# Will this change to a Trainium2 kernel pass its check?

The kernel runs 4 model parts in a row (lintf, samvit, mingru, tinystar) on the 8 cores of one Trainium2 chip. It is written with Tile and Bass and kept as a source tree under src/, which a build step joins into one file. The check builds it, runs it in the instruction-level simulator with the race detector on, and compares the outputs with a reference. The source before the change passes.

## The change

~~~diff
--- a/src/common/consts.py
+++ b/src/common/consts.py
@@ -9,6 +9,7 @@
     ("const", "flag_state", [P, 1], F32),
     ("const", "flag_k", [P, 1], F32),
     ("const", "flag_sums", [P, 1], F32),
+    ("const", "flag_normed", [P, 1], F32),
     ("const", "flag_z", [P, 1], F32),
 ]
 def make(k, s):
--- a/src/common/norm.py
+++ b/src/common/norm.py
@@ -13,11 +13,9 @@
     if who == "act":
         return s.act.activation(out, in_, ACT.Identity, bias=b, scale=g, after=after)
     return s.dve.tensor_scalar(out, in_, g, b, OP.mult, OP.add, after=after)
-def feature_norm(k, s, tag, x, xb, h, kts, width, eps, gain, shift, banks, after, idle=(0, 0, 0)):
+def squares(k, s, tag, x, xb, kts, width, shift, banks, after, idle=(0, 0, 0)):
     _, nd, n = x.shape
-    nk = len(kts)
-    sq, t, rstd = k.t[f"{tag}_sq"], k.t[f"{tag}_t"], k.t[f"{tag}_rstd"]
-    src, m = x, after[0]
+    sq, src, m = k.t[f"{tag}_sq"], x, after[0]
     if shift is not None:
         tot = bank(k, banks[0], [P, n])
         m = mm.chain(s.pe, ((tot, k.t["ones"][:], xb[:, kt, :]) for kt in kts), after=[after[1]])
@@ -29,13 +27,21 @@
     var = bank(k, banks[1], [P, n])
     m = mm.chain(s.pe, ((var, k.t["ones"][:], sq[:, kt, :]) for kt in kts), after=[m], last=[sq])
     mm.idle(k, s, idle[1], idle[2])
+    return centred, m
+def normalize(k, s, tag, x, h, kts, width, eps, gain, shift, banks, after=(None, None)):
+    _, nd, n = x.shape
+    nk = len(kts)
+    t, rstd, src = k.t[f"{tag}_t"], k.t[f"{tag}_rstd"], x if shift is None else k.t[f"{tag}_c"][:]
     for lo, hi in ((0, nd), (nd, nk)):
         if hi > lo:
-            g = s.dve.tensor_tensor(t[:, lo:hi, :], src[:, kts[lo] : kts[lo] + hi - lo, :], vectors.spread(k, gain, lo, hi, n), OP.mult, after=[centred])
-    m = inverse_root(k, s, rstd[:], var, 1.0 / width, eps, [m], last=[k.banks[banks[1]]])
+            g = s.dve.tensor_tensor(t[:, lo:hi, :], src[:, kts[lo] : kts[lo] + hi - lo, :], vectors.spread(k, gain, lo, hi, n), OP.mult, after=[after[0]])
+    m = inverse_root(k, s, rstd[:], bank(k, banks[1], [P, n]), 1.0 / width, eps, [after[1]], last=[k.banks[banks[1]]])
     out = h if shift is None else t
-    m = s.dve.tensor_tensor(out[:, 0:nk, :], t[:, 0:nk, :], spread(rstd[:], nk, n), OP.mult, after=[m, g])
+    m = s.dve.tensor_tensor(out[:, 0:nk, :], t[:, 0:nk, :], spread(rstd[:], nk, n), OP.mult, after=[g, m])
     if shift is not None:
         m = s.dve.tensor_tensor(h[:, 0:nk, :], t[:, 0:nk, :], vectors.spread(k, shift, 0, nk, n), OP.add, after=[m])
     return [m] * nk
+def feature_norm(k, s, tag, x, xb, h, kts, width, eps, gain, shift, banks, after, idle=(0, 0, 0)):
+    marks = squares(k, s, tag, x, xb, kts, width, shift, banks, after, idle)
+    return normalize(k, s, tag, x, h, kts, width, eps, gain, shift, banks, marks)
 
--- a/src/lintf/second.py
+++ b/src/lintf/second.py
@@ -18,6 +18,14 @@
     ready = norm.feature_norm(k, s, "lin", x2[:], x2b[:], k.t["lin_hn"], range(KT), WIDTH, EPS, "lintf_g_m", "lintf_b_m", b["norm"], (xf, xb), idle)
     s.holds(x2, x2b, *(k.t["lin_" + n] for n in ("sq", "c", "t", "rstd", "hn")), k.t["ones"], k.t[EPS], k.t["cols_lintf"])
     return ready
+def norm_piece(k, s, half, first):
+    b, x2, n = plan.REST[half], k.t["lin_x2"], "lin"
+    if first:
+        norm.squares(k, s, n, x2[:], k.t["lin_x2b"][:], range(KT), WIDTH, "lintf_b_m", b["norm"], (None, None))
+        s.holds(x2, k.t["lin_x2b"], k.t["lin_sq"], k.t["lin_c"], k.t["ones"], k.banks[b["norm"][1]])
+    else:
+        norm.normalize(k, s, n, x2[:], k.t["lin_hn"], range(KT), WIDTH, EPS, "lintf_g_m", "lintf_b_m", b["norm"])
+        s.holds(*(k.t["lin_" + n] for n in ("c", "t", "rstd", "hn")), k.t[EPS], k.t["cols_lintf"])
 def up(k, s, ring, ready=(None,) * KT):
     h, hid = k.t["lin_hn"], k.t["lin_hid"]
     w = mm.column_blocks([k.w["lin_up0"], k.w["lin_up1"]], 8)
--- a/src/schedule.py
+++ b/src/schedule.py
@@ -27,7 +27,7 @@
 from src.tinystar import second as tin_second
 SLOTS = 16
 FLAT = "p a b -> p (a b)"
-ORDER = [*range(16), 0, 6, 7, 8, 9, 10, 11, 12, 13, 1, 2]
+ORDER = [*range(16), 6, 7, 8, 9, 1, 10, 11, 12, 13, 0, 2]
 PLANS = (consts.PLAN, vectors.PLAN, lin_plan.TENSORS, sam_plan.TENSORS, min_plan.TENSORS, tin_plan.TENSORS)
 def run(tc, ins, outs):
     with ExitStack() as es:
@@ -77,9 +77,9 @@
 def first_half_output(k):
     with section(k, "lin_output0") as s:
         lin_second.output(k, s, 0, None)
-def first_half_norm(k):
+def first_half_norm(k, first):
     with section(k, "lin_norm0") as s:
-        lin_second.normed(k, s, 0, None, None)
+        lin_second.norm_piece(k, s, 0, first)
 def first_half_mlp(k):
     with section(k, "lin_mlp0") as s:
         ring = Ring(*lin_plan.REST[0]["ring"])
@@ -114,45 +114,49 @@
         sam_second.up(k, s, "o")
     with section(k, "min_gain") as s:
         stats.fold_gain(k, s, vectors.columns(k, s, "mingru", 0))
+    with section(k, "tin_pair_keys") as s:
+        tin_keys.pair_keys(k, s)
     with section(k, "sam_sums") as s:
         s.raises(k.t["flag_sums"], s.act)
         sam_second.sums(k, s)
     exchange.pair_swap(k, "sums", [(k.t["sam_recv"][:], k.t["sam_send"][:])])
-    take(2, "flag_sums")
+    take(3, "flag_sums")
     with section(k, "sam_own") as s:
         sam_second.own(k, s)
     first_half_output(k)
-    with section(k, "tin_pair_keys") as s:
-        tin_keys.pair_keys(k, s)
+    first_half_norm(k, True)
     tables.use(k, "ln_exp")
 def mingru(k, take):
     with section(k, "sam_finish") as s:
-        stats.normed(k, s, sam_second.finish(k, s, 4))
+        sam_second.finish(k, s, 4)
+    exchange.all_gather(k, "x", k.t["min_x"][:], k.t["sam_y"][:, 0:4, :].rearrange(FLAT), "R p c -> S p R c")
+    with section(k, "min_stats") as s:
+        s.raises(k.t["flag_normed"], s.dve)
+        stats.normed(k, s, None)
     exchange.all_gather(k, "normed", k.t["min_h"][:], k.t["min_sh"][:].rearrange(FLAT), "R p c -> S p R c")
-    exchange.all_gather(k, "x", k.t["min_x"][:], k.t["sam_y"][:, 0:4, :].rearrange(FLAT), "R p c -> S p R c")
-    take(2, "min_h")
-    first_half_norm(k)
+    take(2, "flag_normed", pause=1.5)
+    first_half_norm(k, False)
     tables.use(k, "silu")
-    with section(k, "sam_rows") as s:
-        rows.to_rows(k, s, k.t["sam_y"], k.t["sam_rows"][:], sam_plan.ROWS)
-        s.holds(k.t["sam_y"], k.t["sam_rows"], k.t["ident"])
-    with section(k, "tin_cols") as s:
-        vectors.columns(k, s, "tinystar", 1)
     with section(k, "tin_turn") as s:
         tin_keys.turn(k, s, range(6))
+    with section(k, "tin_cols") as s:
+        vectors.columns(k, s, "tinystar", 4)
+    with section(k, "sam_rows") as s:
+        rows.to_rows(k, s, k.t["sam_y"], k.t["sam_rows"][:], sam_plan.ROWS, copy=s.dve.tensor_copy)
+        s.holds(k.t["sam_y"], k.t["sam_rows"], k.t["ident"])
     with section(k, "min_gates") as s:
         s.raises(k.t["flag_z"], s.dve)
         gates.run(k, s)
     tables.use(k, "gelu")
     exchange.all_to_all(k, "z", k.t["min_z"][:], k.t["min_zs"][:].rearrange(FLAT), "R p (S c) -> S p R c")
-    take(5, "flag_z", pause=1.5)
+    take(4, "flag_z")
     with section(k, "min_own") as s:
         own.run(k, s)
+    with section(k, "tin_pair_values") as s:
+        tin_keys.pair_values(k, s)
     first_half_mlp(k)
     outputs.send(k, "y1")
     outputs.send(k, "y0", 0)
-    with section(k, "tin_pair_values") as s:
-        tin_keys.pair_values(k, s)
     take(2)
     outputs.store(k, "y1")
     outputs.store(k, "y0")
--- a/src/setup.py
+++ b/src/setup.py
@@ -11,9 +11,10 @@
     for half in range(2):
         rows = k.ins["lintf_x"][ds(pid * 64 + half * 512, 64), :]
         k.sp.dma_start(out=k.t["lin_x"][half * 64 : half * 64 + 64, :], in_=rows)
-    take(2)
+    take(1)
+    vectors.load(k, "lintf", k.sp)
+    take(1)
     tables.use(k, "ln_exp")
-    vectors.load(k, "lintf", k.sp)
     sam_bias.load(k, k.sp)
     with section(k, "consts") as s:
         mm.idle(k, s, 18, 0, [consts.make(k, s)])
--- a/src/tinystar/keys.py
+++ b/src/tinystar/keys.py
@@ -15,18 +15,18 @@
     for name in ("q", "kn", "vn"):
         s.pool.memset(k.t["tin_" + name][:], 0.0)
     s.holds(m, *(k.t["tin_" + n] for n in ("q", "kn", "vn")))
-def pair_up(k, s, copy, name, slot):
+def pair_up(k, s, name, slot):
     main = k.w[name].rearrange("p (c a) (j e) -> p c a j e", a=2, e=64)
     dst = slot[:, 0:3840].rearrange("p (c j a e) -> p c j a e", c=PAIRS, j=MAIN, a=2)
     for a in range(2):
-        copy(dst[:, :, :, a, :], main[:, :, a])
+        s.dve.tensor_copy(dst[:, :, :, a, :], main[:, :, a])
     k.w[name + "2"], k.w[name + "2_tail"] = dst, slot[:, 3840:4608].rearrange("p (c e) -> p c e", c=PAIRS)
     s.holds(slot, k.slot_of[name])
     return k.w[name + "2_tail"]
 def pair_keys(k, s):
-    tail = pair_up(k, s, s.act.copy, "tin_k", k.slot_of["lin_wo"])
+    tail = pair_up(k, s, "tin_k", k.slot_of["lin_wk"])
     for a in (0, 64):
-        s.act.copy(tail[:, :, a : a + 64], k.w["tin_k_tail"])
+        s.dve.tensor_copy(tail[:, :, a : a + 64], k.w["tin_k_tail"])
 def turn(k, s, pairs):
     main, tail, kt, tt = k.w["tin_k2"], k.w["tin_k2_tail"], k.t["tin_kt"], k.t["tin_tt"]
     ring = Ring(*plan.TURN)
@@ -35,13 +35,13 @@
         ps = bank(k, b, [P, 6, P], BF)
         tiles = [(ps[:, j, :], main[:, c, j].rearrange("p a e -> p (a e)")) for j in range(MAIN)] + [(ps[:, MAIN, :], tail[:, c, :])]
         m = mm.transposes(s.pe, tiles, k.t["ident"][:], after=credit)
-        copy = (s.dve.tensor_copy, s.act.copy)[c % 2]
+        copy = (s.dve.tensor_copy, s.act.copy)[c % 3 == 1]
         copy(kt[:, c], ps[:, 0:MAIN], after=[m])
         ring.free(b, copy(tt[:, c], ps[:, MAIN]))
-    s.holds(kt, tt, k.t["ident"], k.slot_of["lin_wo"], *(k.banks[b] for b in plan.TURN))
+    s.holds(kt, tt, k.t["ident"], k.slot_of["lin_wk"], *(k.banks[b] for b in plan.TURN))
 def pair_values(k, s):
-    tail = pair_up(k, s, s.pool.tensor_copy, "tin_v", k.slot_of["tin_k"])
-    s.pool.memset(tail, 0.0)
+    tail = pair_up(k, s, "tin_v", k.slot_of["tin_k"])
+    m = s.dve.memset(tail, 0.0)
     for a in (0, 64):
-        s.pool.tensor_copy(tail[a : a + 64, :, a : a + 64], k.w["tin_v_tail"][a : a + 64])
+        s.dve.tensor_copy(tail[a : a + 64, :, a : a + 64], k.w["tin_v_tail"][a : a + 64], after=[m])
 
~~~

## Review

The diff splits feature_norm into squares and normalize, and src/lintf/second.py gains norm_piece, which passes None for marks that used to be carried across. What do normed, output and up in the hunk's file read and hold?

~~~text
$ cat -n src/lintf/second.py | sed -n '1,60p'
1	from src.common import gelu, mm, norm, project
2	from src.common.kit import OP, P
3	from src.lintf import plan
4	from src.lintf.config import EPS, HT, KT, N, WIDTH
5	def output(k, s, half, mixed):
6	    b = plan.REST[half]
7	    x, mix, x2, x2b = k.t["lin_x"], k.t["lin_mix"], k.t["lin_x2"], k.t["lin_x2b"]
8	    residual = lambda m: (x[:, m * P : (m + 1) * P], k.t["ident"][:, half * N : half * N + N])
9	    w = mm.column_blocks([k.w["lin_wo"]], KT)
10	    out, m = project.project(k, s, b["out"], w, lambda kt: mix[:, kt, :], KT, KT, N, "lintf_b_o", residual, ready=lambda kt: [mixed])
11	    mm.idle(k, s, half, b["norm"][0])
12	    xb, xf = project.split_sum(k, s, "lin", out, b["out"], [m])
13	    s.holds(x, mix, x2, x2b, k.t["ident"], k.t["vec_lintf"], k.slot_of["lin_wo"])
14	    return xf, xb
15	def normed(k, s, half, xf, xb):
16	    b, x2, x2b = plan.REST[half], k.t["lin_x2"], k.t["lin_x2b"]
17	    idle = (3 * half, 4 * half, b["ring"][0])
18	    ready = norm.feature_norm(k, s, "lin", x2[:], x2b[:], k.t["lin_hn"], range(KT), WIDTH, EPS, "lintf_g_m", "lintf_b_m", b["norm"], (xf, xb), idle)
19	    s.holds(x2, x2b, *(k.t["lin_" + n] for n in ("sq", "c", "t", "rstd", "hn")), k.t["ones"], k.t[EPS], k.t["cols_lintf"])
20	    return ready
21	def up(k, s, ring, ready=(None,) * KT):
22	    h, hid = k.t["lin_hn"], k.t["lin_hid"]
23	    w = mm.column_blocks([k.w["lin_up0"], k.w["lin_up1"]], 8)
24	    marks = gelu.up(k, s, ring, lambda kt: h[:, kt, :], ready, w, KT, HT, N, "lintf_b_mup", hid)
25	    s.holds(h, hid, k.t["ident"], k.t["vec_lintf"], k.slot_of["lin_up0"], k.slot_of["lin_up1"])
26	    return marks
27	def down(k, s, ring, half, xf=None, ready=(None,) * HT):
28	    hid, y = k.t["lin_hid"], k.t[f"lin_y{half}"]
29	    w = mm.row_blocks([k.w["lin_down0"], k.w["lin_down1"]], 8)
30	    for _, b, out, m in gelu.down(k, s, ring, hid, ready, w, HT, KT, N, "lintf_b_mdown"):
31	        m = ring.free(b, s.dve.tensor_tensor(y[:], out, k.t["lin_x2"][:], OP.add, after=[m, xf], last=[k.banks[b]]))
32	    s.holds(hid, y, k.t["lin_x2"], k.t["ident"], k.t["vec_lintf"], k.slot_of["lin_down0"], k.slot_of["lin_down1"])
33	    return m
~~~

Those lines showed that normed holds x2, x2b, sq, c, t, rstd and hn, while banks come from plan.REST[half]; norm_piece leaves the variance bank filled across sam_finish and min_stats. From that plan import: which bank numbers are b["norm"], b["out"] and b["ring"] for half 0, and where do the lin tensors lie?

~~~text
$ cat -n src/lintf/plan.py | sed -n '1,70p'
1	from src.common.kit import BF, F32, P
2	TENSORS = [
3	    ("even", "lin_x", [P, 512], BF),
4	    ("even", "lin_st", [P, 6], F32),
5	    ("even", "lin_mv", [P, 2], F32),
6	    ("even", "lin_rs", [P, 1], F32),
7	    ("even", "lin_xn", [P, 512], BF),
8	    ("even", "lin_h", [P, 4, P], BF),
9	    ("even", "lin_min", [P, 512], F32),
10	    ("even", "lin_k", [P, 512], BF),
11	    ("even", "lin_v", [P, 4, 129], BF),
12	    ("even", "lin_part", [P, 4, 65], BF),
13	    ("recv", "lin_parts", [P, 8, 260], BF),
14	    ("even", "lin_q", [P, 4, P], BF),
15	    ("even", "lin_sbd", [P, 4, P], BF),
16	    ("even", "lin_ksum", [P, 4, 1], F32),
17	    ("even", "lin_qk", [P, 4, 64], BF),
18	    ("even", "lin_r", [P, 4, 64], F32, "lin_xn"),
19	    ("even", "lin_mix", [P, 4, 64], BF),
20	    ("even", "lin_x2", [P, 4, 64], F32),
21	    ("even", "lin_x2b", [P, 4, 64], BF, "lin_xn"),
22	    ("even", "lin_sq", [P, 4, 64], BF),
23	    ("even", "lin_c", [P, 4, 64], F32, "lin_k"),
24	    ("even", "lin_t", [P, 4, 64], F32, "lin_v"),
25	    ("even", "lin_rstd", [P, 64], F32, "lin_part"),
26	    ("even", "lin_hn", [P, 4, 64], BF),
27	    ("even", "lin_hid", [P, 16, 64], BF, "lin_min"),
28	    ("even", "lin_y0", [P, 4, 64], BF),
29	    ("even", "lin_y1", [P, 4, 64], BF),
30	    ("even", "lin_rows1", [64, 512], BF, "lin_h"),
31	]
32	TP, COLS, K, V, STATE, Q, TOTAL = (0, 1, 4, 5), 7, 2, 3, (4, 5), 6, 7
33	REST = {
34	    1: dict(den=0, num=1, out=2, norm=(3, 4), ring=(7, 5, 6), rows=0),
35	    0: dict(den=0, num=1, out=2, norm=(3, 0), ring=(1, 2, 3), rows=0),
36	}
~~~

Those lines gave half 0 norm=(3, 0), out=2, ring=(1, 2, 3): the variance sits in bank 0, and lin_c lies in lin_k with lin_t in lin_v. The risks named so far are bank 0 reused before normalize reads it, and lost marks. From the schedule.py hunks: which sections and takes stand between lin_output0 and lin_norm0?

~~~text
$ cat -n src/schedule.py | sed -n '27,106p'
27	from src.tinystar import second as tin_second
28	SLOTS = 16
29	FLAT = "p a b -> p (a b)"
30	ORDER = [*range(16), 0, 6, 7, 8, 9, 10, 11, 12, 13, 1, 2]
31	PLANS = (consts.PLAN, vectors.PLAN, lin_plan.TENSORS, sam_plan.TENSORS, min_plan.TENSORS, tin_plan.TENSORS)
32	def run(tc, ins, outs):
33	    with ExitStack() as es:
34	        k = Kit(tc, ins, outs)
35	        es.enter_context(arena.placed(k, PLANS, SLOTS, min_plan.APART))
36	        k.gathers = outputs.gathers(k)
37	        es.enter_context(exchange.opened(k, k.gathers))
38	        es.enter_context(tc.manual_schedule())
39	        groups = [*lin_loads.loads(ins), *sam_loads.loads(ins), *min_loads.loads(ins), *tin_loads.loads(ins)]
40	        groups[14:14] = [tin_loads.past(ins, "k")]
41	        groups[17:17] = [tin_loads.past(ins, "v")]
42	        take = Stream(k, groups, ORDER).take
43	        setup.first(k, take)
44	        lintf(k, take)
45	        samvit(k, take)
46	        mingru(k, take)
47	        tinystar(k, take)
48	def lintf(k, take):
49	    with section(k, "lin_in") as s:
50	        s.raises(k.t["flag_state"], s.act, s.dve)
51	        state.run(k, s, norm_in.run(k, s, norm_in.stats(k, s)))
52	    exchange.all_gather(k, "state", k.t["lin_parts"][:], k.t["lin_part"][:].rearrange(FLAT), "R p c -> S p R c")
53	    take(7, "flag_state", pause=1.5)
54	    with section(k, "lin_q") as s:
55	        query.run(k, s)
56	    with section(k, "sam_bias_in") as s:
57	        sam_bias.prepare(k, s)
58	    vectors.load(k, "samvit", k.pool)
59	    vectors.load(k, "mingru", k.pool)
60	    setup.zeros(k)
61	    with section(k, "cols_lintf") as s:
62	        vectors.columns(k, s, "lintf", 2)
63	    k.filler = sam_bias.filler(k)
64	    with section(k, "lin_attend1") as s:
65	        x2 = lin_second.output(k, s, 1, mix.mixed(k, s, 1, mix.state(k, s)))
66	        ready = lin_second.normed(k, s, 1, *x2)
67	        tables.use(k, "gelu")
68	        ring = Ring(*lin_plan.REST[1]["ring"])
69	        sam_bias.collect(k, s, ring)
70	        lin_second.down(k, s, ring, 1, x2[0], lin_second.up(k, s, ring, ready))
71	    tables.use(k, "ln_exp")
72	    with section(k, "cols_samvit") as s:
73	        vectors.columns(k, s, "samvit", 3)
74	def first_half_mixed(k):
75	    with section(k, "lin_mixed0") as s:
76	        mix.mixed(k, s, 0)
77	def first_half_output(k):
78	    with section(k, "lin_output0") as s:
79	        lin_second.output(k, s, 0, None)
80	def first_half_norm(k):
81	    with section(k, "lin_norm0") as s:
82	        lin_second.normed(k, s, 0, None, None)
83	def first_half_mlp(k):
84	    with section(k, "lin_mlp0") as s:
85	        ring = Ring(*lin_plan.REST[0]["ring"])
86	        marks = lin_second.up(k, s, ring)
87	        tables.use(k, "ln_exp")
88	        m = lin_second.down(k, s, ring, 0, None, marks)
89	        rows.to_rows(k, s, k.t["lin_y0"], k.t["lin_rows0"][:], lin_plan.REST[0]["rows"], [m])
90	        s.holds(k.t["lin_rows0"])
91	def samvit(k, take):
92	    with section(k, "sam_norm") as s:
93	        project_in.normed(k, s)
94	    with section(k, "sam_k") as s:
95	        s.raises(k.t["flag_k"], s.act)
96	        project_in.keys(k, s)
97	    exchange.pair_swap(k, "k", [(k.t["sam_k"][:, 1], k.t["sam_k"][:, 0])])
98	    take(7, "flag_k")
99	    with section(k, "sam_v") as s:
100	        project_in.values(k, s)
101	    exchange.pair_swap(k, "v", [(k.t["sam_v"][64:128, :], k.t["sam_v"][0:64, :])])
102	    with section(k, "sam_q") as s:
103	        project_in.queries(k, s)
104	        rows.to_rows(k, s, k.t["lin_y1"], k.t["lin_rows1"][:], lin_plan.REST[1]["rows"])
105	        s.holds(k.t["lin_rows1"], k.t["lin_y1"])
106	    outputs.send(k, "y0", 1)
~~~

The later half of the same file holds the sections of the minGRU stage named in the diff. From those schedule.py hunks: in which order do sam_sums, sam_own, sam_finish, the takes and the TinyStar key sections stand before the change?

~~~text
$ cat -n src/schedule.py | sed -n '107,185p'
107	    vectors.load(k, "tinystar", k.pool)
108	    first_half_mixed(k)
109	    with section(k, "sam_attention") as s:
110	        sam_second.attend(k, s, sam_attention.run(k, s))
111	    exchange.pair_swap(k, "hidden_in", [(k.t["sam_hp"][:], k.t["sam_ho"][:])])
112	    tables.use(k, "gelu")
113	    with section(k, "sam_up_own") as s:
114	        sam_second.up(k, s, "o")
115	    with section(k, "min_gain") as s:
116	        stats.fold_gain(k, s, vectors.columns(k, s, "mingru", 0))
117	    with section(k, "sam_sums") as s:
118	        s.raises(k.t["flag_sums"], s.act)
119	        sam_second.sums(k, s)
120	    exchange.pair_swap(k, "sums", [(k.t["sam_recv"][:], k.t["sam_send"][:])])
121	    take(2, "flag_sums")
122	    with section(k, "sam_own") as s:
123	        sam_second.own(k, s)
124	    first_half_output(k)
125	    with section(k, "tin_pair_keys") as s:
126	        tin_keys.pair_keys(k, s)
127	    tables.use(k, "ln_exp")
128	def mingru(k, take):
129	    with section(k, "sam_finish") as s:
130	        stats.normed(k, s, sam_second.finish(k, s, 4))
131	    exchange.all_gather(k, "normed", k.t["min_h"][:], k.t["min_sh"][:].rearrange(FLAT), "R p c -> S p R c")
132	    exchange.all_gather(k, "x", k.t["min_x"][:], k.t["sam_y"][:, 0:4, :].rearrange(FLAT), "R p c -> S p R c")
133	    take(2, "min_h")
134	    first_half_norm(k)
135	    tables.use(k, "silu")
136	    with section(k, "sam_rows") as s:
137	        rows.to_rows(k, s, k.t["sam_y"], k.t["sam_rows"][:], sam_plan.ROWS)
138	        s.holds(k.t["sam_y"], k.t["sam_rows"], k.t["ident"])
139	    with section(k, "tin_cols") as s:
140	        vectors.columns(k, s, "tinystar", 1)
141	    with section(k, "tin_turn") as s:
142	        tin_keys.turn(k, s, range(6))
143	    with section(k, "min_gates") as s:
144	        s.raises(k.t["flag_z"], s.dve)
145	        gates.run(k, s)
146	    tables.use(k, "gelu")
147	    exchange.all_to_all(k, "z", k.t["min_z"][:], k.t["min_zs"][:].rearrange(FLAT), "R p (S c) -> S p R c")
148	    take(5, "flag_z", pause=1.5)
149	    with section(k, "min_own") as s:
150	        own.run(k, s)
151	    first_half_mlp(k)
152	    outputs.send(k, "y1")
153	    outputs.send(k, "y0", 0)
154	    with section(k, "tin_pair_values") as s:
155	        tin_keys.pair_values(k, s)
156	    take(2)
157	    outputs.store(k, "y1")
158	    outputs.store(k, "y0")
159	    with section(k, "min_attend") as s:
160	        min_second.attend(k, s)
161	    with section(k, "min_mlp") as s:
162	        min_second.mlp(k, s)
163	    tables.use(k, "ln_exp")
164	def tinystar(k, take):
165	    with section(k, "tin_attention") as s:
166	        ready = queries.normed(k, s)
167	        q = queries.spread_heads(k, s, ready)
168	        mk, mv = queries.new_key_value(k, s)
169	        p = tin_attention.probabilities(k, s, tin_attention.maxima(k, s, q, mk))
170	        tin_second.attend(k, s, tin_attention.values(k, s, p, mv))
171	    tables.use(k, "gelu")
172	    exchange.all_gather(k, "step", k.t["tin_hh"][:], k.t["tin_hn"][:].rearrange(FLAT), "R p c -> S p R c")
173	    with section(k, "min_rows") as s:
174	        rows.to_rows(k, s, k.t["min_y"], k.t["min_rows"][:], min_plan.ROWS)
175	        s.holds(k.t["min_y"], k.t["min_rows"], k.t["ident"])
176	    outputs.send(k, "y2")
177	    with section(k, "tin_mlp") as s:
178	        tin_second.mlp(k, s)
179	    exchange.all_to_all(k, "step_sums", k.t["tin_parts"][:], k.t["tin_part"][:].rearrange(FLAT), "R p (S c) -> S p R c")
180	    outputs.store(k, "y2")
181	    with section(k, "tin_finish") as s:
182	        m = tin_second.finish(k, s)
183	        for i, copy in enumerate((s.act.copy, s.dve.tensor_copy)):
184	            y, out = k.t["tin_y"][:, 3 * i : 3 * i + 3, :], k.t["tin_rows"][0:12, 384 * i : 384 * i + 384]
185	            rows.to_rows(k, s, y, out, tin_plan.ROWS[i], [m], copy)
~~~

Those lines placed lin_output0, tin_pair_keys, sam_finish, two all_gathers and take(2) before lin_norm0. The risks named so far are bank 0 overwritten by sam_finish, slots 1 and 9 reloaded earlier, tin_k2 over lin_wk, and "x" arriving before min_h. From lin_wk, flag names, banks and holds in the diff: where are slots, banks and flags used?

~~~text
$ grep -rnE 'lin_wk|def (holds|raises|section|idle|bank|columns|finish|all_gather|loads|past|split_sum|use)\b|class |k\.banks\b|\.banks =|TURN =|ROWS =|APART|slot_of =|flag_' src
src/outputs.py:19:def finish(k):
src/tinystar/queries.py:15:    mq = s.dve.tensor_scalar_mul(qs[:], out, SCALE, after=[m], last=[k.banks[plan.Q]])
src/tinystar/queries.py:24:    s.holds(h, qs, q, k.t["swap"], k.t["ident"], k.t["vec_tinystar"], k.slot_of["tin_wq"], k.banks[plan.SWAP])
src/tinystar/queries.py:30:    mk = s.act.copy(kn[:, 0:N], kp, after=[m], last=[k.banks[plan.KN]])
src/tinystar/plan.py:38:TURN = (1, 2)
src/tinystar/plan.py:44:MLP, SUM, ROWS = (7, 0, 1), 2, (3, 4)
src/tinystar/attention.py:37:    s.holds(m1, m2, m3, mx, d, k.banks[plan.MAX])
src/tinystar/attention.py:45:    s.holds(p, *(k.t["tin_" + n] for n in ("kt", "tt", "q", "kn", "masks")), *(k.banks[b] for b in plan.S))
src/tinystar/attention.py:68:    s.holds(vn, rinv, mix, tmp, p, k.t["ones"], k.t["swap"], k.slot_of["tin_k"], *(k.banks[b] for b in (plan.MIX, plan.ACROSS)))
src/tinystar/loads.py:6:def past(ins, c):
src/tinystar/loads.py:9:def loads(ins):
src/tinystar/keys.py:41:    s.holds(kt, tt, k.t["ident"], k.slot_of["lin_wo"], *(k.banks[b] for b in plan.TURN))
src/tinystar/second.py:24:        ring.free(b, next(copies)(dst, out.rearrange("p m (r c) -> p m r c", c=N), after=[m], last=[k.banks[b]]))
src/tinystar/second.py:26:def finish(k, s):
src/tinystar/second.py:31:    m = s.dve.tensor_tensor(y[:].rearrange("p a b -> p (a b)"), out, x2[:].rearrange("p a b -> p (a b)"), OP.add, after=[m], last=[k.banks[plan.SUM]])
src/samvit/project_in.py:13:    s.act.copy(k_all[:, 0], out, after=[m], last=[k.banks[plan.K], k_all])
src/samvit/project_in.py:22:        (s.dve.tensor_copy, s.act.copy)[g](v_all[0:N, at], out, after=[m], last=[k.banks[plan.V[g]], v_all])
src/samvit/project_in.py:29:    s.holds(h, q, k.t["ident"], k.t["vec_samvit"], k.slot_of["sam_wq"], k.banks[plan.Q])
src/samvit/bias.py:8:ROWS = SHIFTS * HEADS
src/samvit/bias.py:42:        ring.free(b, s.dve.tensor_copy(k.t["sam_pb"][:, 3 * g : 3 * g + 3, :], bank(k, b, [P, 3, P]), after=[m], last=[k.banks[b]]))
src/samvit/plan.py:44:MLP, ROWS = (4, 5, 6, 7, 1), 2
src/samvit/attention.py:17:        m = s.act.activation(p[:, j, :], out[:, i, :], ACT.Exp, bias=mx[:, j : j + 1], after=[m], last=[k.banks[plan.S[g]]] if i == PER - 1 else ())
src/samvit/attention.py:24:    return copy(pt[:, at, :], tp, after=[m], last=[k.banks[plan.PT[g]]])
src/samvit/attention.py:34:    m = s.dve.tensor_tensor(mix[:], out, rinv[:], OP.mult, after=[m, md], last=[k.banks[plan.MIX]])
src/samvit/loads.py:2:def loads(ins):
src/samvit/second.py:28:        s.act.copy(k.t["sam_send"][:, lo : lo + KT // 2, :], out, after=[m], last=[k.t["sam_send"], k.banks[b]])
src/samvit/second.py:32:        s.dve.tensor_tensor(k.t["sam_own"][:, at, :], out, k.t["sam_x2"][:, at, :], OP.add, after=[m], last=[k.banks[b]])
src/samvit/second.py:34:def finish(k, s, first):
src/schedule.py:35:        es.enter_context(arena.placed(k, PLANS, SLOTS, min_plan.APART))
src/schedule.py:50:        s.raises(k.t["flag_state"], s.act, s.dve)
src/schedule.py:53:    take(7, "flag_state", pause=1.5)
src/schedule.py:95:        s.raises(k.t["flag_k"], s.act)
src/schedule.py:98:    take(7, "flag_k")
src/schedule.py:118:        s.raises(k.t["flag_sums"], s.act)
src/schedule.py:121:    take(2, "flag_sums")
src/schedule.py:144:        s.raises(k.t["flag_z"], s.dve)
src/schedule.py:148:    take(5, "flag_z", pause=1.5)
src/common/mm.py:9:class Filler:
src/common/mm.py:21:def idle(k, s, n, b, after=()):
src/common/mm.py:23:    ones, out = k.t["ones"], k.banks[b]
(91 lines in all)
~~~

In that list TURN is banks 1 and 2, and samvit MLP is banks 4, 5, 6, 7 and 1; the rest of its lines were cut off. From src/samvit/second.py:34, the finish used in sam_finish: which banks does it write while bank 0 waits, and does it hold sam_y for the split-off min_stats?

~~~text
$ cat -n src/samvit/second.py | sed -n '1,60p'
1	from src.common import gelu, mm, norm, project
2	from src.common.kit import OP
3	from src.common.ring import Ring
4	from src.samvit import plan
5	from src.samvit.config import EPS, FOLD, HT, KT, N, WIDTH
6	def attend(k, s, mixed):
7	    y, mix, x2, x2b, h = (k.t[n] for n in ("lin_y1", "sam_mix", "sam_x2", "sam_x2b", "sam_ho"))
8	    residual = lambda m: (k.t["ident"][:], y[:, FOLD[m], :])
9	    w = mm.column_blocks([k.w["sam_wo"]], KT)
10	    out, m = project.project(k, s, plan.OUT, w, lambda kt: mix[:, kt, :], KT, KT, N, "samvit_b_o", residual, ready=lambda kt: [mixed])
11	    xb, xf = project.split_sum(k, s, "sam", out, plan.OUT, [m])
12	    idle = (3, 4, plan.MLP[0])
13	    norm.feature_norm(k, s, "sam", x2[:], x2b[:], h, range(KT), WIDTH, EPS, "samvit_g_m", "samvit_b_m", plan.NORM_M, (xf, xb), idle)
14	    s.holds(y, mix, x2, x2b, h, *(k.t["sam_" + n] for n in ("sq", "c", "t", "rstd")), k.slot_of["sam_wo"])
15	    s.holds(*(k.t[n] for n in ("ident", "ones", EPS, "vec_samvit", "cols_samvit")))
16	def up(k, s, who):
17	    h, hid = k.t["sam_h" + who], k.t["sam_hid" + who]
18	    w = mm.column_blocks([k.w["sam_up0"], k.w["sam_up1"]], 6)
19	    ring = Ring(*plan.UP[who])
20	    s.holds(h, hid, k.t["ident"], k.t["vec_samvit"], k.slot_of["sam_up0"], k.slot_of["sam_up1"])
21	    return gelu.up(k, s, ring, lambda kt: h[:, kt, :], [None] * KT, w, KT, HT, N, "samvit_b_up", hid, per=4)
22	def down(k, s, who, ready, bias=None):
23	    s.holds(k.t["sam_hid" + who], k.slot_of["sam_down0"], k.slot_of["sam_down1"])
24	    w = mm.row_blocks([k.w["sam_down0"], k.w["sam_down1"]], 6)
25	    return gelu.down(k, s, Ring(*plan.DOWN[who]), k.t["sam_hid" + who], ready, w, HT, KT, N, bias, parts=2)
26	def sums(k, s):
27	    for lo, b, out, m in down(k, s, "p", up(k, s, "p")):
28	        s.act.copy(k.t["sam_send"][:, lo : lo + KT // 2, :], out, after=[m], last=[k.t["sam_send"], k.banks[b]])
29	def own(k, s):
30	    for lo, b, out, m in down(k, s, "o", [None] * HT, "samvit_b_down"):
31	        at = slice(lo, lo + KT // 2)
32	        s.dve.tensor_tensor(k.t["sam_own"][:, at, :], out, k.t["sam_x2"][:, at, :], OP.add, after=[m], last=[k.banks[b]])
33	    s.holds(k.t["sam_own"], k.t["sam_x2"], k.t["ident"], k.t["vec_samvit"])
34	def finish(k, s, first):
35	    y, own, recv = k.t["sam_y"], k.t["sam_own"], k.t["sam_recv"]
36	    marks = [s.dve.tensor_tensor(y[:, at, :], own[:, at, :], recv[:, at, :], OP.add) for at in (slice(0, first), slice(first, KT))]
37	    s.holds(y, own, recv)
38	    return marks[0]
~~~

The diff moves stats.normed, whose lines have not been printed, from sam_finish to the new section min_stats and passes it None for the mark. From schedule.py:130: which banks and tiles does stats.normed touch, what does it hold, and what does it return or wait for?

~~~text
$ cat -n src/mingru/stats.py | sed -n '1,60p'
1	from src.common import mm, norm, vectors
2	from src.common.arena import bank
3	from src.common.kit import ACT, OP, P
4	from src.mingru import plan
5	from src.mingru.config import EPS, KT, WIDTH
6	def fold_gain(k, s, cols):
7	    w = k.w["min_w3"]
8	    for kt in range(KT):
9	        s.dve.tensor_scalar(w[:, kt], w[:, kt], vectors.column(k, "mingru_g_a", kt), None, OP.mult, after=[cols])
10	    s.dve.tensor_scalar(k.t["min_halfb"][:], vectors.column(k, "mingru_b_f"), 1.5, 0.5, OP.add, OP.mult)
11	    s.holds(k.slot_of["min_w3"], k.t["min_halfb"], k.t["cols_mingru"])
12	def normed(k, s, m):
13	    x, sq, rs, sh = k.t["sam_y"][:, 0:KT, :], k.t["min_ssq"], k.t["min_srs"], k.t["min_sh"]
14	    m = s.act.activation(sq[:], x, ACT.Square, after=[m])
15	    var = bank(k, plan.STATS, [P, 64])
16	    m = mm.chain(s.pe, ((var, k.t["ones"][:], sq[:, kt, :]) for kt in range(KT)), after=[m])
17	    m = norm.inverse_root(k, s, rs[:], var, 1.0 / WIDTH, EPS, [m], last=[k.banks[plan.STATS]])
18	    m = s.dve.tensor_tensor(sh[:], x, norm.spread(rs[:], KT, 64), OP.mult, after=[m])
19	    s.holds(k.t["sam_y"], sq, rs, sh, k.t["ones"], k.t[EPS])
20	    return m
~~~

The previous list cut off section, holds, raises and bank, which the split sections use; src/common/kit.py is named by the import in second.py:2. Does it define section and holds?

~~~text
$ cat -n src/common/kit.py | sed -n '1,80p'
1	from concourse import mybir
2	BF = mybir.dt.bfloat16
3	F32 = mybir.dt.float32
4	ACT = mybir.ActivationFunctionType
5	OP = mybir.AluOpType
6	X = mybir.AxisListType.X
7	P = 128
8	class Kit:
9	    def __init__(self, tc, ins, outs):
10	        self.tc, self.nc, self.ins, self.outs = tc, tc.nc, ins, outs
11	        nc = tc.nc
12	        self.pe, self.act, self.dve, self.pool, self.sp = nc.tensor, nc.scalar, nc.vector, nc.gpsimd, nc.sync
13	        self.t, self.banks, self.w, self.slot_of, self.filler = {}, [], {}, {}, None
14	        self.sems = {name: tc.alloc_semaphore(f"lane_{name}") for name in ("pe", "act", "dve", "pool", "vectors", "vectors_pool")}
~~~

Those lines showed that finish uses DVE and holds sam_y, that stats.normed writes bank plan.STATS, and that kit.py defines neither section nor holds. From STATS, section and all_gather in the printed lines: which bank is STATS, and where are these helpers defined?

~~~text
$ grep -rnE 'STATS\b.*= |APART =|^(DOWN|UP)\b|"(lin_wk|lin_wo|lin_wv|lin_wq)"|def (section|placed|bank|holds|raises|all_gather|columns|split_sum|inverse_root|idle|opened|take|use)\b|class |groups\.append|_w[kvqo]"\]' src
src/tinystar/queries.py:13:    w = mm.column_blocks([k.w["tin_wq"]], KT)
src/tinystar/queries.py:24:    s.holds(h, qs, q, k.t["swap"], k.t["ident"], k.t["vec_tinystar"], k.slot_of["tin_wq"], k.banks[plan.SWAP])
src/tinystar/queries.py:27:    h, kn, vn, wkk, wv = (*(k.t["tin_" + n] for n in ("h", "kn", "vn")), k.w["tin_wkk"], k.w["tin_wv"])
src/tinystar/keys.py:27:    tail = pair_up(k, s, s.act.copy, "tin_k", k.slot_of["lin_wo"])
src/tinystar/keys.py:41:    s.holds(kt, tt, k.t["ident"], k.slot_of["lin_wo"], *(k.banks[b] for b in plan.TURN))
src/tinystar/second.py:10:    w = mm.column_blocks([k.w["tin_wo"]], KT)
src/tinystar/second.py:14:    s.holds(y, mix, x2, x2b, hn, *(k.t["tin_" + n] for n in ("sq", "c", "t", "rstd")), k.slot_of["tin_wo"])
src/samvit/project_in.py:12:    out, m = project.project(k, s, plan.K, mm.column_blocks([k.w["sam_wk"]], KT), lambda kt: h[:, kt, :], KT, KT, N, "samvit_b_k")
src/samvit/project_in.py:14:    s.holds(h, k.t["ident"], k.t["vec_samvit"], k.slot_of["sam_wk"])
src/samvit/project_in.py:16:    h, v_all, wv = k.t["sam_h"], k.t["sam_v"], k.w["sam_wv"]
src/samvit/project_in.py:23:    s.holds(h, k.t["ident"], k.t["vec_samvit"], k.slot_of["sam_wv"])
src/samvit/project_in.py:26:    out, m = project.project(k, s, plan.Q, mm.column_blocks([k.w["sam_wq"]], KT), lambda kt: h[:, kt, :], KT, KT, N, "samvit_b_q")
src/samvit/project_in.py:29:    s.holds(h, q, k.t["ident"], k.t["vec_samvit"], k.slot_of["sam_wq"], k.banks[plan.Q])
src/samvit/plan.py:45:UP = {"o": (4, 5, 6), "p": (7, 1, 4)}
src/samvit/plan.py:46:DOWN = {"p": (5, 6), "o": (7, 1)}
src/samvit/second.py:9:    w = mm.column_blocks([k.w["sam_wo"]], KT)
src/samvit/second.py:14:    s.holds(y, mix, x2, x2b, h, *(k.t["sam_" + n] for n in ("sq", "c", "t", "rstd")), k.slot_of["sam_wo"])
src/common/mm.py:9:class Filler:
src/common/mm.py:21:def idle(k, s, n, b, after=()):
src/common/norm.py:6:def inverse_root(k, s, out, var, scale, eps, after, last=()):
src/common/section.py:3:class Lane:
src/common/section.py:24:class Section:
src/common/section.py:29:    def holds(self, *tensors):
src/common/section.py:31:    def raises(self, flag, *lanes):
src/common/section.py:42:def section(k, name):
src/common/kit.py:8:class Kit:
src/common/arena.py:36:def placed(k, plans, slots, apart=()):
src/common/arena.py:48:def bank(k, i, shape, dtype=F32, base=0):
src/common/stream.py:21:class Stream:
src/common/stream.py:48:    def take(self, n, *names, sent=False, pause=0):
src/common/tables.py:2:def use(k, name):
src/common/project.py:10:def split_sum(k, s, tag, out, b, after):
src/common/vectors.py:41:def columns(k, s, layer, b):
src/common/ring.py:1:class Ring:
src/common/ring.py:4:    def take(self):
src/common/exchange.py:20:def opened(k, gathers):
src/common/exchange.py:26:def all_gather(k, name, dst, src, pattern):
src/mingru/plan.py:29:APART = [(("lin_x2", "lin_hn", "lin_hid", "lin_y0"), ("min_own", "min_zs")), (("lin_x2", "lin_hn"), ("min_th", "min_feed", "min_side", "min_keep", "min_shut", "min_trail"))]
src/mingru/plan.py:30:STATS = 3
src/mingru/second.py:9:    w = lambda kt, m: k.w["min_wo"][:, kt, m * P : (m + 1) * P]
(52 lines in all)
~~~

Those lines gave STATS = 3, which is banks[0] of half 0 and not bank 0, and put section, placed and Stream in src/common; the lin_wk lines of src/lintf were not among those shown. APART names lin_x2 and lin_hn but not lin_c, which now stays live across min_stats. Where are the min_ tensors declared, and which lines name lin_wk?

~~~text
$ grep -rnE '^    \("[a-z]+", "min_[a-z0-9]+"|"lin_w[kvqo]"|ins\[?.*lin_|^    \("[a-z]+", "sam_(recv|own|y)"' src
src/tinystar/keys.py:27:    tail = pair_up(k, s, s.act.copy, "tin_k", k.slot_of["lin_wo"])
src/tinystar/keys.py:41:    s.holds(kt, tt, k.t["ident"], k.slot_of["lin_wo"], *(k.banks[b] for b in plan.TURN))
src/samvit/plan.py:28:    ("odd", "sam_own", [P, 6, 64], F32, "sam_c"),
src/samvit/plan.py:32:    ("odd", "min_xt", [P, 4, 320], BF, "sam_x2"),
src/samvit/plan.py:35:    ("recv", "sam_recv", [P, 6, 64], BF),
src/samvit/plan.py:36:    ("odd", "sam_y", [P, 6, 64], BF),
src/mingru/plan.py:3:    ("recv", "min_h", [P, 8, 256], BF),
src/mingru/plan.py:4:    ("recv", "min_x", [P, 8, 256], BF),
src/mingru/plan.py:5:    ("odd", "min_sh", [P, 4, 64], BF),
src/mingru/plan.py:6:    ("odd", "min_srs", [P, 64], F32),
src/mingru/plan.py:7:    ("recv", "min_z", [P, 8, 40], BF),
src/mingru/plan.py:8:    ("odd", "min_ssq", [P, 4, 64], BF),
src/mingru/plan.py:9:    ("even", "min_own", [P, 4, 40], BF),
src/mingru/plan.py:10:    ("const", "min_halfb", [P, 1], F32),
src/mingru/plan.py:11:    ("even", "min_th", [P, 320], F32),
src/mingru/plan.py:12:    ("even", "min_feed", [P, 320], F32),
src/mingru/plan.py:13:    ("even", "min_side", [P, 320], F32),
src/mingru/plan.py:14:    ("even", "min_keep", [P, 320], F32),
src/mingru/plan.py:15:    ("even", "min_shut", [P, 320], F32),
src/mingru/plan.py:16:    ("even", "min_trail", [P, 320], F32),
src/mingru/plan.py:17:    ("even", "min_zs", [P, 8, 40], BF),
src/mingru/plan.py:18:    ("even", "min_x2", [P, 4, 40], F32),
src/mingru/plan.py:19:    ("even", "min_x2b", [P, 4, 40], BF),
src/mingru/plan.py:20:    ("even", "min_sq", [P, 4, 40], BF),
src/mingru/plan.py:21:    ("even", "min_t", [P, 4, 40], F32),
src/mingru/plan.py:22:    ("even", "min_rstd", [P, 40], F32),
src/mingru/plan.py:23:    ("even", "min_hm", [P, 4, 40], BF),
src/mingru/plan.py:24:    ("even", "min_act", [P, 12, 40], F32, "min_th"),
src/mingru/plan.py:25:    ("even", "min_hid", [P, 12, 40], BF, "min_keep"),
src/mingru/plan.py:26:    ("even", "min_y", [P, 4, 40], BF),
src/mingru/plan.py:27:    ("even", "min_rows", [40, 512], BF),
src/lintf/query.py:8:    h, wq, q = k.t["lin_h"], k.w["lin_wq"], k.t["lin_q"]
src/lintf/query.py:16:    s.holds(h, q, k.t["lin_min"], k.t["vec_lintf"], k.t["ident"], k.slot_of["lin_wq"], k.banks[plan.Q])
src/lintf/state.py:18:    kp, mms = by_rows(k, plan.K, k.w["lin_wk"], "lintf_b_k")
src/lintf/state.py:20:    vp, mms = by_rows(k, plan.V, k.w["lin_wv"], "lintf_b_v")
src/lintf/state.py:33:    s.holds(k.t["lin_h"], kk, v, part, tmp, k.t["vec_first"], k.t["ident"], k.slot_of["lin_wk"], *(k.banks[b] for b in (plan.K, plan.V, *plan.STATE)))
src/lintf/loads.py:3:    yield [("lin_wk", cols(ins["lintf_w_k"])), ("lin_wv", cols(ins["lintf_w_v"]))]
src/lintf/loads.py:4:    yield [("lin_wq", cols(ins["lintf_w_q"])), ("lin_wo", cols(ins["lintf_w_o"]))]
src/lintf/second.py:9:    w = mm.column_blocks([k.w["lin_wo"]], KT)
src/lintf/second.py:13:    s.holds(x, mix, x2, x2b, k.t["ident"], k.t["vec_lintf"], k.slot_of["lin_wo"])
~~~

Those lines put lin_wk with lin_wv in group 0 and lin_wo in group 1, and min_sh, min_srs and min_ssq in odd while lin_c is even. From the reordered sections: tin_turn writes tin_kt before sam_rows reads sam_y (odd). From placed and bank in arena.py: do the even, odd, recv and const tensors share bytes, and what is a bank?

~~~text
$ cat -n src/common/arena.py | sed -n '1,60p'
1	from contextlib import contextmanager
2	from src.common.kit import BF, F32, P
3	PRIVATE = ("const", "recv", "keys")
4	SHARED = ("even", "odd")
5	SLOT = 4608
6	def size_of(shape, dtype):
7	    n = 4 if dtype == F32 else 2
8	    for s in shape[1:]:
9	        n *= s
10	    return (n + 31) // 32 * 32
11	def layout(plans, slots):
12	    end = {r: 0 for r in PRIVATE + SHARED}
13	    spots = {}
14	    for plan in plans:
15	        at = {r: end[r] if r in PRIVATE else 0 for r in end}
16	        for region, name, shape, dtype, *over in plan:
17	            assert name not in spots, name
18	            if over:
19	                spots[name] = spots[over[0]]
20	                continue
21	            spots[name] = (region, at[region])
22	            at[region] += size_of(shape, dtype)
23	        for r in end:
24	            end[r] = max(end[r], at[r])
25	    base, total = {}, slots * SLOT * 2
26	    for r in PRIVATE + SHARED:
27	        base[r], total = total, total + end[r]
28	    return {name: base[region] + at for name, (region, at) in spots.items()}, total
29	def check_apart(plans, spots, apart):
30	    size = {name: size_of(shape, dtype) for plan in plans for _, name, shape, dtype, *_ in plan}
31	    for ones, others in apart:
32	        for a in ones:
33	            for b in others:
34	                assert spots[a] + size[a] <= spots[b] or spots[b] + size[b] <= spots[a], (a, b)
35	@contextmanager
36	def placed(k, plans, slots, apart=()):
37	    nc = k.nc
38	    spots, total = layout(plans, slots)
39	    check_apart(plans, spots, apart)
40	    with nc.sbuf_tensor("arena", [P, total // 2], BF) as arena:
41	        base = nc.lookup_mloc(arena).addr
42	        for plan in plans:
43	            for _, name, shape, dtype, *_ in plan:
44	                k.t[name] = nc.alloc_sbuf_tensor_at(name, list(shape), dtype, offset=base + spots[name])
45	        k.slots = [nc.alloc_sbuf_tensor_at(f"slot{i}", [P, SLOT], BF, offset=base + i * SLOT * 2) for i in range(slots)]
46	        k.banks = [nc.alloc_psum_tensor(f"bank{i}", [P, 512], F32) for i in range(8)]
47	        yield
48	def bank(k, i, shape, dtype=F32, base=0):
49	    n = 1
50	    for s in shape[1:]:
51	        n *= s
52	    ap = k.banks[i][:, :]
53	    if dtype == BF:
54	        ap = ap.bitcast(BF)
55	    ap = ap[base : base + shape[0], 0:n]
56	    if len(shape) == 3:
57	        ap = ap.rearrange("p (a b) -> p a b", a=shape[1])
58	    return ap
~~~

Those lines showed recv, keys and const private, even and odd reused per plan, 32-byte rounding and raw PSUM banks; nothing written between the two halves in the read code is even. Still open from the diff are bank 3 in squares, bank 2 in to_rows and the handover between sections. Which src/common lines declare banks as last, raise flags, wait or increment?

~~~text
$ grep -rnE 'last\b|flag|self\.(held|tensors|touched|lanes|sems)|wait_ge|then_inc|critical|centred|wait_for|\.sems\[' src/common
src/common/mm.py:1:def chain(pe, mms, after=(), last=()):
src/common/mm.py:8:    return pe.count(inst, last)
src/common/mm.py:15:        for (out, lhsT, rhs), first, last in self.todo[:n]:
src/common/mm.py:16:            inst = s.pe.engine.matmul(out, lhsT, rhs, start=first, stop=last)
src/common/mm.py:17:            if last:
src/common/mm.py:31:def transposes(pe, pairs, ident, after=(), last=()):
src/common/mm.py:35:    return pe.count(inst, last)
src/common/norm.py:6:def inverse_root(k, s, out, var, scale, eps, after, last=()):
src/common/norm.py:7:    m = s.act.activation(out, var, ACT.Ln, bias=k.t[eps][:], scale=scale, after=after, last=last)
src/common/norm.py:9:def reciprocal(k, s, out, in_, eps, after, last=()):
src/common/norm.py:10:    m = s.act.activation(out, in_, ACT.Ln, bias=k.t[eps][:] if eps else 0.0, after=after, last=last)
src/common/norm.py:25:        m = s.dve.scalar_tensor_tensor(src, spread(tot, nd, n), -1.0 / width, x, OP.mult, OP.add, after=[m, after[0]], last=[k.banks[banks[0]]])
src/common/norm.py:27:    centred = m
src/common/norm.py:30:    m = mm.chain(s.pe, ((var, k.t["ones"][:], sq[:, kt, :]) for kt in kts), after=[m], last=[sq])
src/common/norm.py:34:            g = s.dve.tensor_tensor(t[:, lo:hi, :], src[:, kts[lo] : kts[lo] + hi - lo, :], vectors.spread(k, gain, lo, hi, n), OP.mult, after=[centred])
src/common/norm.py:35:    m = inverse_root(k, s, rstd[:], var, 1.0 / width, eps, [m], last=[k.banks[banks[1]]])
src/common/section.py:10:                self.engine.wait_ge(lane.sem, n)
src/common/section.py:12:    def count(self, inst, last=()):
src/common/section.py:13:        inst.then_inc(self.sem, 1)
src/common/section.py:15:        if last:
src/common/section.py:16:            self.done.setdefault((self.sem, self.n), []).extend(t[:] for t in last)
src/common/section.py:20:        def counted(*args, after=(), last=(), **kw):
src/common/section.py:22:            return self.count(call(*args, **kw), last)
src/common/section.py:26:        self.done, self.held, self.flags = {}, [], []
src/common/section.py:27:        self.lanes = [Lane(n, getattr(k, n), k.sems[n], self.done) for n in NAMES]
src/common/section.py:28:        self.pe, self.act, self.dve, self.pool = self.lanes
src/common/section.py:30:        self.held += [t[:] for t in tensors]
src/common/section.py:31:    def raises(self, flag, *lanes):
src/common/section.py:33:            lane.engine.clobber_nop([lane.engine.lower_ap(flag[:])])
src/common/section.py:34:        self.flags += [(lane, flag) for lane in lanes]
src/common/section.py:36:        for lane in self.lanes:
src/common/section.py:38:                self.done.setdefault((lane.sem, lane.n), []).extend(self.held)
src/common/section.py:39:        for lane, flag in self.flags:
src/common/section.py:40:            self.done.setdefault((lane.sem, lane.n), []).append(flag[:])
src/common/section.py:44:    with k.tc.tile_critical(name=name, done=s.done):
src/common/kit.py:14:        self.sems = {name: tc.alloc_semaphore(f"lane_{name}") for name in ("pe", "act", "dve", "pool", "vectors", "vectors_pool")}
src/common/stream.py:24:        self.sems = [k.tc.alloc_semaphore(f"load{i}") for i in range(SEMS)]
src/common/stream.py:27:        k, i, group, sem = self.k, self.order[self.next], self.groups[self.next], self.sems[self.next % SEMS]
src/common/stream.py:29:        with k.tc.tile_critical(name=f"load{self.next}", done=done):
src/common/stream.py:34:                    k.sp.dma_start(out=select(view), in_=src).then_inc(sem, 16)
(54 lines in all)
~~~

Those lines gave bank 3 as last on the DVE op of norm.py:25, bank 0 as last on the Ln of line 7, and held tensors as done entries per lane in section.py; to_rows was not among the 40 lines shown. Open are to_rows on bank 2, columns on bank 4, the region of tin_kt and the stream semaphores.

## Verdict

1. The change splits lin_norm0 into squares and normalize around sam_finish and min_stats, moves tin_k2 to the slot of lin_wk, reorders loads and sections, and swaps engines.
2. Bank 0 holds the variance between the halves. min_stats uses STATS = 3; finish uses DVE on SBUF. Bank 3 is last on norm.py:25, bank 0 is held by norm_piece, so the Ln has a declared writer to wait for. On those lines the reuse of bank 0 is closed.
3. lin_c and lin_x2 are even; min_sh, min_srs and min_ssq are odd; min_h and min_x are recv, which arena.py keeps private. No overlap in the window, and the earlier "x" lands on private bytes.
4. The marks now None are replaced by holds: x2, x2b, sq and c in the first half, c, t, rstd and hn in the second; finish and stats.normed both hold sam_y.
5. lin_wo is read by lin_output0 (second.py:9, 13) and shares group 1 with lin_wq; lin_wk is in group 0, last held in state.py:33. The new ORDER reloads slot 0 in the last take, after tin_turn, and slot 1 after lin_output0. Takes sum to 2+7+7+3+2+4+2 = 27 = 16+11.
6. Weighing most and still open are tin_turn before sam_rows (region of tin_kt, bank 2 in to_rows), bank 4 in columns, and the stream semaphores. The keys region is private, so tin_kt is likely apart. Likely outcome: passes.

Forecast: passes.

## The check

~~~text
tile_stack_lintf_samvit_mingru_tinystar.py: 50 modules, 1580 lines
Relative error of output 0 in the simulator: 2.576e-03
Relative error of output 1 in the simulator: 3.557e-03
Relative error of output 2 in the simulator: 4.698e-03
Relative error of output 3 in the simulator: 5.228e-03
1 passed
~~~

## What the pass rests on

The check confirmed the pass with 1 passed and relative errors up to 5.228e-03; it did not show why. The choice that weighs most is the slot of lin_wk in pair_keys, because lin_output0 reads lin_wo later and slot 1 is reloaded at flag_normed. From stream.py:21: where in a slot does a group lie, and how do loads declare the slot?

~~~text
$ cat -n src/common/stream.py | sed -n '1,66p'
1	from math import prod
2	from src.common.arena import SLOT
3	from src.common.kit import P
4	RUN = 1024
5	SEMS = 4
6	PATTERNS = {1: ("p (a) -> p a",), 2: ("p (a b) -> p a b",), 3: ("p (a b c) -> p a b c",)}
7	def whole(src, *shape):
8	    return [(lambda v: v, src)], shape
9	def strips(run, src, *shape):
10	    n = shape[-1]
11	    return [(lambda v, c=c: v[:, :, c : min(c + run, n)], src[:, :, c : min(c + run, n)]) for c in range(0, n, run)], shape
12	def cols(w, lo=0, hi=None, run=RUN):
13	    hi = w.shape[1] if hi is None else hi
14	    return strips(run, w[:, lo:hi].rearrange("(k p) n -> p k n", p=P), w.shape[0] // P, hi - lo)
15	def rows(w, lo, hi):
16	    return strips(RUN, w[lo * P : hi * P, :].rearrange("(k p) n -> p k n", p=P), hi - lo, w.shape[1])
17	def side_by_side(*ws):
18	    kk, n = ws[0].shape
19	    pieces = [(lambda v, i=i: v[:, :, i, :], w[:, :].rearrange("(k p) n -> p k n", p=P)) for i, w in enumerate(ws)]
20	    return pieces, (kk // P, len(ws), n)
21	class Stream:
22	    def __init__(self, k, groups, order):
23	        self.k, self.groups, self.order, self.next = k, list(groups), order, 0
24	        self.sems = [k.tc.alloc_semaphore(f"load{i}") for i in range(SEMS)]
25	        self.gates = k.tc.alloc_semaphore("gate")
26	    def load(self):
27	        k, i, group, sem = self.k, self.order[self.next], self.groups[self.next], self.sems[self.next % SEMS]
28	        slot, at, n, done = k.slots[i], 0, 0, {}
29	        with k.tc.tile_critical(name=f"load{self.next}", done=done):
30	            for name, (pieces, shape) in group:
31	                size = prod(shape)
32	                view = slot[:, at : at + size].rearrange(*PATTERNS[len(shape)], **dict(zip("abc", shape)))
33	                for select, src in pieces:
34	                    k.sp.dma_start(out=select(view), in_=src).then_inc(sem, 16)
35	                    n += 16
36	                k.w[name], k.slot_of[name] = view, slot
37	                at += size
38	            assert at <= SLOT, group
39	            done[(sem, n)] = [slot[:]]
40	        self.next += 1
41	    def gate(self, names, sent=False, pause=0):
42	        k, ts = self.k, [self.k.t[name][:] for name in names]
43	        with k.tc.tile_critical(name=f"gate{self.next}", done={(self.gates, 1): ts}):
44	            (k.sp.clobber_nop if sent else k.sp.keepalive_nop)([k.sp.lower_ap(t) for t in ts])
45	            if pause:
46	                k.sp.nop(cycle_cnt=int(pause * 1200))
47	            k.sp.nop().then_inc(self.gates, 1)
48	    def take(self, n, *names, sent=False, pause=0):
49	        if names:
50	            self.gate(names, sent, pause)
51	        for _ in range(n):
52	            self.load()
~~~

Those lines showed that each view of a group follows the one before it in its slot, and that a load declares the whole slot tensor done, so slot views share one tensor. This patch sends the paired TinyStar keys back to the slot of lin_wo. Does lin_output0, which now follows tin_pair_keys, then multiply by key bytes instead of lin_wo?

The slot of lin_wk guards lin_wo: tin_pair_keys now stands before lin_output0, which still reads lin_wo at second.py:9, so the paired keys need a slot that nobody reads any more. With the slot of lin_wo as target, pair_up and the tail copies write columns 0 to 4608 of it, lin_wo included. The writes are ordered and go through the same slot tensor, so neither the race detector nor the read check should object; output 0 should miss the reference. The load of slot 1 ahead of tin_turn should also replace the keys and spoil the TinyStar output.

~~~diff
--- a/src/tinystar/keys.py
+++ b/src/tinystar/keys.py
@@ -24,7 +24,7 @@
     s.holds(slot, k.slot_of[name])
     return k.w[name + "2_tail"]
 def pair_keys(k, s):
-    tail = pair_up(k, s, "tin_k", k.slot_of["lin_wk"])
+    tail = pair_up(k, s, "tin_k", k.slot_of["lin_wo"])
     for a in (0, 64):
         s.dve.tensor_copy(tail[:, :, a : a + 64], k.w["tin_k_tail"])
 def turn(k, s, pairs):
@@ -38,7 +38,7 @@
         copy = (s.dve.tensor_copy, s.act.copy)[c % 3 == 1]
         copy(kt[:, c], ps[:, 0:MAIN], after=[m])
         ring.free(b, copy(tt[:, c], ps[:, MAIN]))
-    s.holds(kt, tt, k.t["ident"], k.slot_of["lin_wk"], *(k.banks[b] for b in plan.TURN))
+    s.holds(kt, tt, k.t["ident"], k.slot_of["lin_wo"], *(k.banks[b] for b in plan.TURN))
 def pair_values(k, s):
     tail = pair_up(k, s, "tin_v", k.slot_of["tin_k"])
     m = s.dve.memset(tail, 0.0)
~~~

Wrong values are likely: the build and the race detector should accept the kernel, and the comparison with the reference should fail on output 0, the LinTF output, with a large relative error; the TinyStar output is likely wrong too.

~~~text
tile_stack_lintf_samvit_mingru_tinystar.py: 50 modules, 1580 lines
Relative error of output 0 in the simulator: 2.198e+00
Relative error of output 1 in the simulator: 3.557e-03
Relative error of output 2 in the simulator: 4.698e-03
Relative error of output 3 in the simulator: 1.148e-01
E   AssertionError: relative error 2.198399e+00 > 2e-2 in output 0
E   assert 2.1983989822888037 < 0.02
1 failed
~~~

## Why

In the changed src/schedule.py, tin_pair_keys stands before lin_output0, which still reads lin_wo (src/lintf/second.py:9). The change passes with pair_keys in src/tinystar/keys.py writing to the slot of lin_wk, slot 0, whose reload ORDER puts in the last take, after tin_turn. With the slot of lin_wo as target, output 0 had a relative error of 2.198, against 2.576e-03 before, and output 3 had 1.148e-01. In that run slot 1 was also reloaded at flag_normed, ahead of tin_turn, which likely explains output 3; the run does not isolate this. Nor does it test the split norm's bank 0.

In these runs, paired keys written over lin_wo before lin_output0 gave wrong values, while keys written there after that read, or into the slot of lin_wk, held.

Read before the verdict: src/lintf/second.py:1-60, src/lintf/plan.py:1-70, src/schedule.py:27-106, src/schedule.py:107-185, src/samvit/second.py:1-60, src/mingru/stats.py:1-60, src/common/kit.py:1-80, src/common/arena.py:1-60.
